# Will this change to a Trainium2 kernel pass its check?

The kernel runs 3 model parts in a row (tinyllama, hgrn, minicpm2) on the 8 cores of one Trainium2 chip. It is written with Tile and Bass and kept as a source tree under src/, which a build step joins into one file. The check builds it, runs it in the instruction-level simulator with the race detector on, and compares the outputs with a reference. The source before the change passes.

## The change

~~~diff
--- a/src/common/types.py
+++ b/src/common/types.py
@@ -1,7 +1,7 @@
 from concourse import mybir
 BF16, F32 = mybir.dt.bfloat16, mybir.dt.float32
 ALU, ACT, AX = mybir.AluOpType, mybir.ActivationFunctionType, mybir.AxisListType
-PE, SP = mybir.EngineType.PE, mybir.EngineType.SP
+PE, POOL = mybir.EngineType.PE, mybir.EngineType.Pool
 P = 128
 CORES = 8
 ALL = ("core_a", "core_b", "hbm")
--- a/src/hgrn/enter.py
+++ b/src/hgrn/enter.py
@@ -1,21 +1,21 @@
 from src.common import norms
 from src.common.exchange import ROWS
 from src.common.types import ACT
-def prepare(kit, c):
+def send(kit, c):
     nc = kit.nc
     y = kit.kept["t_y"][c]
     gy, sq = kit.take(f"h_gy{c}"), kit.take(f"h_sq0{c}")
-    nc.scalar.activation(sq[:], y[:], ACT.Square)
     for j in range(2):
         nc.vector.tensor_scalar_mul(gy[:, j, :], y[:, j, :], kit.vectors.col("h_g_a", j))
-    kit.kept["h_ready"] = (gy, sq)
-def send(kit, c):
-    (gy, sq), ss = kit.kept.pop("h_ready"), kit.take(f"h_ss0{c}")
+    nc.scalar.activation(sq[:], y[:], ACT.Square)
+    gy_all = kit.boxes.next(c)
+    kit.line.gather(gy_all, gy[:])
+    kit.kept["h_ready"] = (gy_all, sq)
+    return kit.line.last
+def send_sums(kit, c):
+    (gy_all, sq), ss = kit.kept.pop("h_ready"), kit.take(f"h_ss0{c}")
     norms.square_sums(kit, [sq[:, j, :] for j in range(2)], ss[:])
-    gy_all, ss_all = kit.boxes.next(c), kit.boxes.next_row(c)
-    kit.line.gather(gy_all, gy[:])
-    landed = kit.line.last
+    ss_all = kit.boxes.next_row(c)
     kit.line.gather(ss_all, ss[:], ROWS)
     kit.kept.setdefault("h_in", []).append((gy_all, ss_all))
-    return landed
 
--- a/src/hgrn/plan.py
+++ b/src/hgrn/plan.py
@@ -6,7 +6,7 @@
 SCRATCH = ("pre", "side", "keep", "lose", "feed")
 PLAN = [
     *weights.bufs("h_w_yuf", KT, 3 * CH, 1, "t_attend", "h_mix"),
-    Buf("h_w_o", (CT, 2 * CORES, OWN), BF16, "t_attend", "h_mix"),
+    Buf("h_w_o", (CT, 2 * CORES, OWN), BF16, "t_attend", "h_ffn"),
     *weights.bufs("h_w_gate", KT, HID, 1, "t_attend", "h_ffn"),
     *weights.bufs("h_w_up", KT, HID, 1, "t_attend", "h_ffn"),
     *weights.bufs("h_w_down", CORES * len(HID_TILES), OWN, 1, "h_project", "h_close"),
--- a/src/schedule.py
+++ b/src/schedule.py
@@ -7,7 +7,7 @@
 from src.common.kit import Kit
 from src.common.outputs import Outputs
 from src.common.stream import Stream
-from src.common.types import PE
+from src.common.types import PE, POOL
 from src.hgrn import enter as h_enter
 from src.hgrn import ffn as h_ffn
 from src.hgrn import oproj as h_oproj
@@ -35,7 +35,7 @@
         arena = Arena(sbuf, plan)
         mail = boxes.Boxes(arena)
         kit = Kit(tc, tc.nc, ins, outs, arena, Banks(psum), Stream(tc), mail, Line(tc, mail.all()))
-        with tc.manual_schedule(engines={PE}):
+        with tc.manual_schedule(engines={PE, POOL}):
             first_loads(kit)
             first_layer(kit)
             second_layer(kit)
@@ -84,25 +84,27 @@
     tail = ahead.steps()
     steps.run(tail[:1])
     steps.run(t_ffn.down(kit, 0))
-    h_enter.prepare(kit, 0)
+    landed = h_enter.send(kit, 0)
     steps.run(tail[1:2])
-    ahead.release(h_enter.send(kit, 0))
-    steps.run(tail[2:])
+    h_enter.send_sums(kit, 0)
+    steps.run(tail[2:4])
+    ahead.release(landed)
+    steps.run(tail[4:])
     push(h_ffn.down_loads(kit) + m_cache.key_loads(kit) + m_qkv.loads(kit))
     steps.run(h_project.steps(kit, 0))
     h_oproj.send(kit, 0)
     steps.run(t_ffn.down(kit, 1))
-    h_enter.prepare(kit, 1)
+    h_enter.send(kit, 1)
     h_oproj.run(kit, 0)
-    h_enter.send(kit, 1)
+    h_enter.send_sums(kit, 1)
     m_cache.turn_keys(kit, Evac(kit.nc), range(0, 4))
     steps.run(h_project.steps(kit, 1))
     h_oproj.send(kit, 1)
     push(m_cache.value_loads(kit))
+    steps.run(h_ffn.gate_up(kit, 0).steps())
+    h_oproj.run(kit, 1)
     m_setup.blanks(kit)
     m_qkv.double(kit)
-    steps.run(h_ffn.gate_up(kit, 0).steps())
-    h_oproj.run(kit, 1)
     steps.run(h_ffn.down(kit, 0))
     m_cache.turn_keys(kit, Evac(kit.nc), range(4, 12))
     steps.run(h_ffn.gate_up(kit, 1).steps())
~~~

## Review

The change moves h_enter sends earlier, widens h_w_o in src/hgrn/plan.py to h_ffn, and puts POOL under manual order in src/schedule.py. What is the order of steps in first_loads and first_layer of src/schedule.py?

~~~text
$ cat -n src/schedule.py | sed -n '1,80p'
1	from src.common import boxes, consts, outputs, steps, workspace
2	from src.common.arena import Arena
3	from src.common.banks import Banks
4	from src.common.chunks import COUNT
5	from src.common.evac import Evac
6	from src.common.exchange import Line
7	from src.common.kit import Kit
8	from src.common.outputs import Outputs
9	from src.common.stream import Stream
10	from src.common.types import PE
11	from src.hgrn import enter as h_enter
12	from src.hgrn import ffn as h_ffn
13	from src.hgrn import oproj as h_oproj
14	from src.hgrn import plan as h_plan
15	from src.hgrn import project as h_project
16	from src.hgrn import vectors as h_vectors
17	from src.minicpm2 import attention as m_attention
18	from src.minicpm2 import cache as m_cache
19	from src.minicpm2 import close as m_close
20	from src.minicpm2 import ffn as m_ffn
21	from src.minicpm2 import oproj as m_oproj
22	from src.minicpm2 import plan as m_plan
23	from src.minicpm2 import qkv as m_qkv
24	from src.minicpm2 import setup as m_setup
25	from src.tinyllama import attention as t_attention
26	from src.tinyllama import embed as t_embed
27	from src.tinyllama import ffn as t_ffn
28	from src.tinyllama import oproj as t_oproj
29	from src.tinyllama import plan as t_plan
30	from src.tinyllama import qkv as t_qkv
31	from src.tinyllama import vectors as t_vectors
32	def run(tc, ins, outs):
33	    plan = [*consts.PLAN, *workspace.PLAN, *boxes.PLAN, *outputs.PLAN, *t_plan.PLAN, *h_plan.PLAN, *m_plan.PLAN]
34	    with tc.sbuf_pool(name="arena", bufs=1) as sbuf, tc.psum_pool(name="banks", bufs=1) as psum:
35	        arena = Arena(sbuf, plan)
36	        mail = boxes.Boxes(arena)
37	        kit = Kit(tc, tc.nc, ins, outs, arena, Banks(psum), Stream(tc), mail, Line(tc, mail.all()))
38	        with tc.manual_schedule(engines={PE}):
39	            first_loads(kit)
40	            first_layer(kit)
41	            second_layer(kit)
42	            third_layer(kit)
43	def first_loads(kit):
44	    push = kit.stream.push
45	    push(t_embed.loads(kit))
46	    kit.start()
47	    t_embed.small_loads(kit)
48	    push(t_qkv.loads(kit))
49	    kit.find_core()
50	    push(t_oproj.loads(kit))
51	def first_layer(kit):
52	    push = kit.stream.push
53	    t_embed.run(kit)
54	    t_qkv.double_key(kit)
55	    t_qkv.run(kit)
56	    late = t_ffn.loads(kit)
57	    push(late[:6])
58	    t_vectors.add(kit)
59	    h_vectors.add(kit)
60	    m_setup.vectors(kit)
61	    t_attention.start(kit)
62	    t_attention.scores(kit, 0)
63	    t_attention.scores(kit, 1)
64	    t_attention.mix(kit, 0)
65	    t_attention.scores(kit, 2)
66	    t_attention.mix(kit, 1)
67	    t_oproj.send(kit, 0)
68	    t_attention.mix(kit, 2)
69	    t_oproj.send(kit, 1)
70	    kit.vectors.finish()
71	    h_project.biases(kit)
72	    m_setup.matrices(kit)
73	    for c in range(COUNT):
74	        mark = t_oproj.run(kit, c)
75	    push(late[6:] + t_ffn.down_loads(kit), after=mark)
76	    wave = t_ffn.gate_up(kit, 0).wave_steps(4)
77	    steps.run(wave[:1])
78	    push(h_project.loads(kit) + h_oproj.loads(kit) + h_ffn.loads(kit))
79	    steps.run(wave[1:])
80	def second_layer(kit):
~~~

Lines 1 to 79 of src/schedule.py gave the order of first_loads and first_layer; the body of second_layer and the stages of the buffers were not in them. What is the order of steps from line 80 on, and does any line there open or close a stage?

~~~text
$ cat -n src/schedule.py | sed -n '80,159p'
80	def second_layer(kit):
81	    push = kit.stream.push
82	    ahead = t_ffn.gate_up(kit, 1)
83	    ahead.block()
84	    tail = ahead.steps()
85	    steps.run(tail[:1])
86	    steps.run(t_ffn.down(kit, 0))
87	    h_enter.prepare(kit, 0)
88	    steps.run(tail[1:2])
89	    ahead.release(h_enter.send(kit, 0))
90	    steps.run(tail[2:])
91	    push(h_ffn.down_loads(kit) + m_cache.key_loads(kit) + m_qkv.loads(kit))
92	    steps.run(h_project.steps(kit, 0))
93	    h_oproj.send(kit, 0)
94	    steps.run(t_ffn.down(kit, 1))
95	    h_enter.prepare(kit, 1)
96	    h_oproj.run(kit, 0)
97	    h_enter.send(kit, 1)
98	    m_cache.turn_keys(kit, Evac(kit.nc), range(0, 4))
99	    steps.run(h_project.steps(kit, 1))
100	    h_oproj.send(kit, 1)
101	    push(m_cache.value_loads(kit))
102	    m_setup.blanks(kit)
103	    m_qkv.double(kit)
104	    steps.run(h_ffn.gate_up(kit, 0).steps())
105	    h_oproj.run(kit, 1)
106	    steps.run(h_ffn.down(kit, 0))
107	    m_cache.turn_keys(kit, Evac(kit.nc), range(4, 12))
108	    steps.run(h_ffn.gate_up(kit, 1).steps())
109	    push(m_oproj.loads(kit) + m_ffn.loads(kit))
110	    steps.run(h_ffn.down(kit, 1))
111	def third_layer(kit):
112	    m_qkv.enter(kit)
113	    done = Outputs(kit)
114	    toks = [[done.turn(layer, c, kit.kept[name][c]) for c in range(COUNT)] for layer, name in enumerate(("t_y", "h_y"))]
115	    m_qkv.run(kit)
116	    m_attention.scores(kit)
117	    for c in range(COUNT):
118	        for i in range(2):
119	            done.store(c, i, toks[0][c], kit.outs[0])
120	    m_attention.mix(kit)
121	    m_oproj.run(kit)
122	    for c in range(COUNT):
123	        for i in range(2):
124	            done.store(c, i, toks[1][c], kit.outs[1])
125	    m_ffn.run(kit)
126	    m_close.run(kit)
~~~

Lines 80 to 126 of src/schedule.py gave the order of second_layer and third_layer, and no line there opens or closes a stage. How does src/common/exchange.py issue a gather, and which semaphores does it use?

~~~text
$ cat -n src/common/exchange.py | sed -n '1,80p'
1	from src.common.stream import SYNC
2	from src.common.types import CORES
3	CHIP = [list(range(CORES))]
4	MOVES = 48
5	SPREAD = "R p j t -> S p R j t"
6	ROWS = "R p t -> S (R p) t"
7	class Line:
8	    def __init__(self, tc, boxes):
9	        self.tc = tc
10	        with tc.collective(replica_groups=CHIP, shared_outs=boxes, sems=MOVES, stream="line") as self.cc:
11	            self.cc.wait_entry_barrier(synchronizes=boxes)
12	            self.free = list(self.cc.sems)
13	    def gather(self, dst, src, pattern=SPREAD, after=None):
14	        sem = self.free.pop(0)
15	        inc = self.cc.remote_dma_broadcast_einops(dst, src, remote_sem=sem, repeat=pattern)
16	        if after is not None:
17	            self.tc.add_manual_dep(self.cc.last_trigger.ins, after.ins.name, SYNC, reason="the receivers' buffer is free by then")
18	        self.last = self.cc.wait_inc(sem, inc, acquire=[dst])
~~~

The schedule lines did not show how memory is placed. How does src/common/arena.py turn the stage names of a Buf into an address, and what does it check for overlap?

~~~text
$ cat -n src/common/arena.py | sed -n '1,80p'
1	from dataclasses import dataclass
2	from concourse import mybir
3	from src.common.chunks import COUNT
4	from src.common.epochs import INDEX
5	ALIGN = 64
6	LIMIT = 207 * 1024
7	SMALL = 1024
8	@dataclass(frozen=True)
9	class Buf:
10	    name: str
11	    shape: tuple
12	    dtype: object
13	    born: str
14	    dies: str
15	    @property
16	    def bytes(self):
17	        n = mybir.dt.size(self.dtype)
18	        for extent in self.shape[1:]:
19	            n *= extent
20	        return -(-n // ALIGN) * ALIGN
21	    def meets(self, other):
22	        return INDEX[self.born] <= INDEX[other.dies] and INDEX[other.born] <= INDEX[self.dies]
23	def each(name, shape, dtype, born, dies):
24	    return [Buf(f"{name}{c}", shape, dtype, born, dies) for c in range(COUNT)]
25	def fit(order):
26	    at, top, placed = {}, 0, []
27	    for b in order:
28	        spot = 0
29	        for lo, hi in sorted((at[p.name], at[p.name] + p.bytes) for p in placed if p.meets(b)):
30	            if spot + b.bytes <= lo:
31	                break
32	            spot = max(spot, hi)
33	        at[b.name] = spot
34	        top = max(top, spot + b.bytes)
35	        placed.append(b)
36	    return at, top
37	def pack(bufs, rounds=600):
38	    order = sorted(bufs, key=lambda b: (b.bytes < SMALL, INDEX[b.born] - INDEX[b.dies], -b.bytes))
39	    large = sum(b.bytes >= SMALL for b in bufs)
40	    at, top = fit(order)
41	    seed = 1
42	    for _ in range(rounds):
43	        if top <= LIMIT:
44	            break
45	        seed = (seed * 1103515245 + 12345) % 2**31
46	        i, j = seed // 7 % large, seed // 7919 % large
47	        trial = list(order)
48	        trial.insert(j, trial.pop(i))
49	        found = fit(trial)
50	        if found[1] <= top:
51	            order, (at, top) = trial, found
52	    assert top <= LIMIT, f"the plan needs {top} bytes a partition"
53	    return at
54	class Arena:
55	    def __init__(self, pool, bufs):
56	        self.pool, self.bufs, self.at = pool, {b.name: b for b in bufs}, pack(bufs)
57	        assert len(self.bufs) == len(bufs), "two buffers of one name"
58	    def take(self, name):
59	        b = self.bufs.pop(name)
60	        return self.pool.tile(list(b.shape), b.dtype, name=name, offset=self.at[name])
61	    def again(self, name):
62	        b = self.bufs[name]
63	        return self.pool.tile(list(b.shape), b.dtype, name=name, offset=self.at[name])
64	    def take_chunks(self, name, count):
65	        return [self.take(f"{name}{i}") for i in range(count)]
~~~

exchange.py pops one of 48 semaphores per gather; arena.py packs from stage intervals, limit 207 * 1024 bytes. The hazards to test: re-packed memory from h_w_o; Pool program order against gathers and memsets; the moved release. What does src/tinyllama/ffn.py build, and on which box?

~~~text
$ cat -n src/tinyllama/ffn.py | sed -n '1,80p'
1	from src.common import glu, norms
2	from src.common.stream import Load
3	from src.common.types import CORES, P
4	from src.common.weights import Weights, rows, zipped
5	from src.tinyllama.config import D, GU_PARTS, HID_TILES, KT
6	def loads(kit):
7	    kit.kept["t_w_gu"] = pair = [Weights(kit, f"t_w_{name}", KT, GU_PARTS) for name in ("gate", "up")]
8	    return zipped(*[w.loads((0, rows(kit.ins[f"tinyllama_w_{name}"]))) for w, name in zip(pair, ("gate", "up"))])
9	def down_loads(kit):
10	    kit.kept["t_w_down"] = w = Weights(kit, "t_w_down", CORES * len(HID_TILES), 2)
11	    src = kit.ins["tinyllama_w_down"].rearrange("(r n) f -> n r f", r=CORES)
12	    out = []
13	    for part, tile in enumerate(w.tiles):
14	        by_core = tile[:].rearrange("p (r i) f -> p r i f", i=len(HID_TILES))
15	        cores = slice(part * CORES // 2, (part + 1) * CORES // 2)
16	        out.append(Load(tile, tuple((by_core[0:m, :, i, :], src[lo : lo + m, cores]) for i, (lo, m) in enumerate(HID_TILES))))
17	    return out
18	def gate_up(kit, c):
19	    gx_all, ss_all = kit.kept["t_feed"][c]
20	    rstd, hid = kit.take(f"t_rstd{c}"), kit.take(f"t_hid{c}")
21	    last, m = len(HID_TILES) - 1, HID_TILES[-1][1]
22	    kit.nc.gpsimd.memset(hid[m:P, last, :], 0.0)
23	    factors = norms.Factors(kit, ss_all, kit.take(f"t_rstd_col{c}"), rstd, D)
24	    feed = [(2 * r + j, P, gx_all[:, r, j, :]) for r in range(CORES) for j in range(2)]
25	    return glu.GateUp(kit, feed, kit.kept["t_w_gu"], HID_TILES, factors, hid, box(kit))
26	def box(kit):
27	    return kit.boxes.hidden(0, len(HID_TILES))
28	def down(kit, c):
29	    y = kit.take(f"t_y{c}")
30	    kit.kept.setdefault("t_y", []).append(y)
31	    return glu.Down(kit, box(kit), kit.kept["t_w_down"], HID_TILES, kit.kept["t_x1"][c][:], y[:]).steps()
~~~

src/tinyllama/ffn.py builds a GateUp and a Down on the hid box, but did not show block and release. What do block, release and held in src/common/glu.py do to the order of gathers?

~~~text
$ cat -n src/common/glu.py | sed -n '1,80p'
1	from src.common import norms
2	from src.common.matmul import accumulate
3	from src.common.types import ACT, P
4	class GateUp:
5	    def __init__(self, kit, feed, weights, tiles, factors, hid, box):
6	        self.kit, self.feed, self.weights, self.tiles, self.factors, self.hid = kit, feed, weights, tiles, factors, hid
7	        self.box, self.after, self.held, self.blocked = box, None, [], False
8	    def steps(self):
9	        return [lambda i=i: self.tile(i) for i in range(len(self.tiles))]
10	    def wave_steps(self, parts):
11	        return [*[lambda n=n: self.wave(n, parts) for n in range(parts)], self.settle]
12	    def wave(self, n, parts):
13	        nc, t = self.kit.nc, self.hid.shape[-1]
14	        if n == 0:
15	            self.banks = [self.kit.bank("acc", [P, 2, t]) for _ in self.tiles]
16	            self.factors.sums()
17	        lo, hi = len(self.feed) * n // parts, len(self.feed) * (n + 1) // parts
18	        for ps, (first, m) in zip(self.banks, self.tiles):
19	            for at, (k, rows, x) in enumerate(self.feed[lo:hi], lo):
20	                for half, w in enumerate(self.weights):
21	                    nc.tensor.matmul(ps[0:m, half, :], w.at(k, first, m, rows), x, start=at == half == 0, stop=at == len(self.feed) - 1, skip_group_check=True)
22	        if n == 0:
23	            self.factors.spread()
24	    def settle(self):
25	        for i, ps in enumerate(self.banks):
26	            self.leave(i, ps)
27	    def tile(self, i):
28	        nc, (lo, m), t = self.kit.nc, self.tiles[i], self.hid.shape[-1]
29	        if i == 0:
30	            self.factors.sums()
31	        ps = self.kit.bank("acc", [P, 2, t])
32	        for half, w in enumerate(self.weights):
33	            accumulate(nc, ps[0:m, half, :], [(w.at(k, lo, m, rows), x) for k, rows, x in self.feed])
34	        if i == 0:
35	            self.factors.spread()
36	        self.leave(i, ps)
37	    def leave(self, i, ps):
38	        nc, m, t = self.kit.nc, self.tiles[i][1], self.hid.shape[-1]
39	        both, act = self.kit.glu_work(i)
40	        nc.vector.tensor_mul(both[0:m], ps[0:m], self.factors.out[0:m].unsqueeze(1).to_broadcast([m, 2, t]))
41	        nc.scalar.activation(act[0:m], both[0:m, 0, :], ACT.Silu)
42	        nc.vector.tensor_mul(self.hid[0:m, i, :], act[0:m], both[0:m, 1, :])
43	        if i % 2:
44	            self.held.append(i - 1)
45	            self.send()
46	    def block(self):
47	        self.blocked = True
48	    def release(self, after):
49	        self.after, self.blocked = after, False
50	        self.send()
51	    def send(self):
52	        while self.held and not self.blocked:
53	            i = self.held.pop(0)
54	            self.kit.line.gather(self.box[:, :, i : i + 2, :], self.hid[:, i : i + 2, :], after=self.after)
55	class Down:
56	    def __init__(self, kit, box, w_down, tiles, x1, out):
57	        self.kit, self.box, self.w, self.tiles, self.x1, self.out = kit, box, w_down, tiles, x1, out
58	    def steps(self):
59	        pairs = range(0, len(self.tiles), 2)
60	        return [*[lambda i=i: self.pair(i) for i in pairs], self.leave]
61	    def pair(self, first):
62	        nc, t, last = self.kit.nc, self.out.shape[-1], len(self.tiles)
63	        if first == 0:
64	            self.ps = self.kit.bank("acc", [P, 2, t])
65	        for r in range(self.box.shape[1]):
66	            for i in range(first, min(first + 2, last)):
67	                m = self.tiles[i][1]
68	                for j in range(2):
69	                    begin, end = first == r == i == j == 0, r == self.box.shape[1] - 1 and i == last - 1
70	                    lhsT = self.w.at(r * last + i, j * P, P, m)
71	                    nc.tensor.matmul(self.ps[:, j, :], lhsT, self.box[0:m, r, i, :], start=begin, stop=end, skip_group_check=True)
72	    def leave(self):
73	        self.kit.nc.vector.tensor_add(self.out, self.ps[:], self.x1)
~~~

The looks showed that block holds hid gathers until release, and that the hid gathers sent from release on carry a manual dependency on the passed instruction, if one is passed. Which buffers of src/minicpm2/plan.py are born in h_ffn, where the longer h_w_o may push them?

~~~text
$ cat -n src/minicpm2/plan.py | sed -n '1,70p'
1	from src.common import weights
2	from src.common.arena import Buf
3	from src.common.types import BF16, CORES, F32, P
4	from src.minicpm2.config import B, CACHE_PARTS, D, E, G, HEADS, HID, HID_TILES, KT, PAIRS, PAST, POS_TILES
5	ROW = PAST + 1
6	QKV = G * 2 * E + 2 * E + E
7	PLAN = [
8	    *weights.bufs("m_k_sb", B, POS_TILES * E, CACHE_PARTS, "h_project", "h_ffn"),
9	    Buf("m_v_sb", (P, B, POS_TILES * E), BF16, "h_ffn", "m_attend"),
10	    Buf("m_kT", (P, PAIRS, ROW), BF16, "h_mix", "m_attend"),
11	    Buf("m_w_once", (P, KT, (G + 2) * E), BF16, "h_mix", "h_ffn"),
12	    Buf("m_w_qkv", (P, KT, QKV), BF16, "h_ffn", "m_qkv"),
13	    Buf("m_w_o", (E, G, D), BF16, "h_ffn", "m_mix"),
14	    *weights.bufs("m_w_gate", KT, HID, 1, "h_close", "m_ffn"),
15	    *weights.bufs("m_w_up", KT, HID, 1, "h_close", "m_ffn"),
16	    Buf("m_w_down", (P, HID_TILES, D), BF16, "h_close", "m_ffn"),
17	    Buf("m_rot", (P, P), BF16, "start", "m_qkv"),
18	    Buf("m_pick", (P, E), BF16, "start", "m_mix"),
19	    Buf("m_spread", (B, HEADS), BF16, "start", "m_attend"),
20	    Buf("m_qb", (P, (PAIRS + 1) * HEADS), BF16, "h_ffn", "m_attend"),
21	    Buf("m_sq", (P, KT, B), BF16, "m_qkv", "m_ffn"),
22	    Buf("m_xg", (P, KT, B), F32, "m_qkv", "m_qkv"),
23	    Buf("m_h", (P, KT, B), BF16, "m_qkv", "m_qkv"),
24	    Buf("m_rstd_col", (B, 1), F32, "m_qkv", "m_qkv"),
25	    Buf("m_rstd", (P, B), F32, "m_qkv", "m_qkv"),
26	    Buf("m_raw", (P, G + 1, B), BF16, "m_qkv", "m_qkv"),
27	    Buf("m_v_new", (B, 2, E), BF16, "m_qkv", "m_attend"),
28	    Buf("m_v_rep", (HEADS, P), BF16, "m_qkv", "m_attend"),
29	    Buf("m_p", (HEADS, ROW), BF16, "m_attend", "m_attend"),
30	    Buf("m_top", (HEADS, 1), F32, "m_attend", "m_attend"),
31	    Buf("m_sum", (HEADS, 1), F32, "m_attend", "m_attend"),
32	    Buf("m_pT", (P, POS_TILES + 3, HEADS), BF16, "m_attend", "m_attend"),
33	    Buf("m_diag", (HEADS, 2, HEADS), BF16, "h_ffn", "m_attend"),
34	    Buf("m_halves", (P, HEADS), BF16, "m_attend", "m_mix"),
35	    Buf("m_mix", (E, B, G), BF16, "m_mix", "m_mix"),
36	    Buf("m_part", (P, KT, B), BF16, "m_mix", "m_ffn"),
37	    Buf("m_x1", (P, KT, B), F32, "m_mix", "m_close"),
38	    Buf("m_gx", (P, KT, B), BF16, "m_ffn", "m_ffn"),
39	    Buf("m_sq2", (P, KT, B), BF16, "m_ffn", "m_ffn"),
40	    Buf("m_rstd2", (B, 1), F32, "m_ffn", "m_ffn"),
41	    Buf("m_rstd_t", (P, B), F32, "m_ffn", "m_ffn"),
42	    Buf("m_both", (P, 2, HID_TILES, B), F32, "m_ffn", "m_ffn"),
43	    Buf("m_act", (P, HID_TILES, B), F32, "m_ffn", "m_ffn"),
44	    Buf("m_hid", (P, HID_TILES, B), BF16, "m_ffn", "m_ffn"),
45	    Buf("m_last", (P, KT, B), BF16, "m_ffn", "m_close"),
46	    Buf("m_y", (P, KT, B), BF16, "m_close", "end"),
47	    Buf("m_y_tok", (B, D), BF16, "m_close", "end"),
48	]
~~~

Lines 102 and 103 of src/schedule.py are moved after h_oproj.run of chunk 1. What do loads and double in src/minicpm2/qkv.py write?

~~~text
$ cat -n src/minicpm2/qkv.py | sed -n '1,70p'
1	from src.common import norms
2	from src.common.chunks import COUNT, WIDTH
3	from src.common.matmul import accumulate
4	from src.common.stream import Load
5	from src.common.types import ACT, P
6	from src.common.weights import rows
7	from src.minicpm2.config import B, D, E, G, KT, OWNERS, PAIRS, PAST, SCALE
8	Q, K = G * 2 * E, 2 * E
9	def loads(kit):
10	    kit.kept["m_w_once"] = once = kit.take("m_w_once")
11	    q, k, v = (rows(kit.ins[f"minicpm2_w_{name}"]) for name in "qkv")
12	    n = G * E
13	    return [Load(once, ((once[:, :, 0:n], q), (once[:, :, n : n + E], k), (once[:, :, n + E :], v)))]
14	def double(kit):
15	    once, w = kit.kept.pop("m_w_once"), kit.take("m_w_qkv")
16	    heads = once[:, :, 0 : (G + 1) * E].rearrange("p k (g e) -> p k g e", e=E)
17	    twice = w[:, :, 0 : Q + K].rearrange("p k (g d e) -> p k g d e", g=G + 1, d=2)
18	    for d in range(2):
19	        kit.nc.gpsimd.tensor_copy(twice[:, :, :, d, :], heads)
20	    kit.nc.gpsimd.tensor_copy(w[:, :, Q + K :], once[:, :, (G + 1) * E :])
21	    kit.kept["m_w_qkv"] = w
22	def enter(kit):
23	    x = kit.boxes.next(COUNT - 1, B)
24	    kit.line.gather(x, kit.kept["h_y"][COUNT - 1][:, :, WIDTH - B : WIDTH])
25	    kit.kept["m_x"] = x[:, 0:OWNERS].rearrange("p r j t -> p (r j) t")
26	def run(kit):
27	    nc = kit.nc
28	    x, w = kit.kept["m_x"], kit.kept.pop("m_w_qkv")
29	    rot = kit.kept["m_mats"][0]
30	    sq, xg, h, rstd = (kit.take(f"m_{name}") for name in ("sq", "xg", "h", "rstd"))
31	    nc.scalar.activation(sq[:], x, ACT.Square)
32	    ps = kit.bank("acc", [B, 1])
33	    accumulate(nc, ps[:], [(sq[:, k, :], kit.consts.ones_col[:]) for k in range(KT)])
34	    nc.vector.tensor_mul(xg[:], x, kit.vectors.cols_of("m_g_a", KT).unsqueeze(2).to_broadcast([P, KT, B]))
35	    col = kit.take("m_rstd_col")
36	    norms.finish(kit, col[:], ps[:], 1.0 / D)
37	    norms.spread(kit, col[:], rstd[:])
38	    nc.vector.tensor_mul(h[:], xg[:], rstd[:].unsqueeze(1).to_broadcast([P, KT, B]))
39	    raw, turned = kit.take("m_raw"), kit.bank("acc", [P, G + 1, B])
40	    ps = kit.bank("acc", [P, G + 1, B])
41	    for g in range(G + 1):
42	        accumulate(nc, ps[:, g, :], [(w[:, k, g * P : (g + 1) * P], h[:, k, :]) for k in range(KT)])
43	    nc.scalar.mul(raw[:, 0:G, :], ps[:, 0:G, :], SCALE)
44	    nc.vector.tensor_copy(raw[:, G, :], ps[:, G, :])
45	    nc.tensor.matmul(turned[:], rot[:], raw[:], start=True, stop=True)
46	    place(kit, turned)
47	    values(kit, h, w)
48	def place(kit, turned):
49	    nc, qb, kT = kit.nc, kit.kept["m_qb"], kit.kept["m_kT"]
50	    slots = qb[:].rearrange("p (i s) -> p i s", s=2 * G * (PAIRS + 1))
51	    for half in range(2):
52	        part = slice(E * half, E * half + E)
53	        src = turned[part].rearrange("p g (i d) -> p d i g", d=2)[:, half]
54	        nc.vector.tensor_copy(slots[part, :, G * half : G * half + G], src[:, :, 0:G])
55	        nc.vector.tensor_copy(kT[part, :, PAST], src[:, :, G])
56	def values(kit, h, w):
57	    nc = kit.nc
58	    v_new, v_rep = kit.take("m_v_new"), kit.take("m_v_rep")
59	    ps = kit.bank("acc", [B, E])
60	    accumulate(nc, ps[:], [(h[:, k, :], w[:, k, Q + K :]) for k in range(KT)])
61	    nc.scalar.copy(v_new[:], ps[:].unsqueeze(1).to_broadcast([B, 2, E]))
62	    rep = kit.bank("acc", [v_rep.shape[0], P])
63	    nc.tensor.matmul(rep[:], kit.kept["m_mats"][2][:], v_new[:], start=True, stop=True)
64	    nc.scalar.copy(v_rep[:], rep[:])
65	    kit.kept["m_v_rep"] = v_rep
~~~

The collective's engine has not been shown by src/common/exchange.py. Where in lib/concourse are remote_dma_broadcast_einops, wait_inc, last_trigger and wait_entry_barrier defined?

~~~text
$ grep -rnE 'def (remote_dma_broadcast_einops|wait_inc|wait_entry_barrier|last_trigger|collective|manual_schedule)|last_trigger' lib/concourse
(library or docs, not printed)
~~~

The grep hits put wait_inc at line 727 of lib/concourse/tile.py. On which engine does wait_inc run?

~~~text
$ cat -n lib/concourse/tile.py | sed -n '705,784p'
(library or docs, not printed)
~~~

The grep hits gave the broadcast at lib/concourse/tile.py line 952. On which engine is its trigger issued?

~~~text
$ cat -n lib/concourse/tile.py | sed -n '950,1025p'
(library or docs, not printed)
~~~

Broadcasts are issued by gpsimd. The reader of h_w_o was not seen. What do send and run in src/hgrn/oproj.py take and read?

~~~text
$ cat -n src/hgrn/oproj.py | sed -n '1,40p'
1	from src.common import norms
2	from src.common.exchange import ROWS
3	from src.common.matmul import accumulate
4	from src.common.stream import Load
5	from src.common.types import ACT, ALU, CORES, P
6	from src.common.weights import rows
7	from src.hgrn.config import CT, D, OWN
8	def loads(kit):
9	    kit.kept["h_w_o"] = w = kit.take("h_w_o")
10	    src = kit.ins["hgrn_w_o"][:, kit.own_clipped(OWN, D)]
11	    return [Load(w, ((w[:], rows(src, CT)),))]
12	def send(kit, c):
13	    got = kit.boxes.next(c)[0:CT]
14	    kit.line.gather(got, kit.kept["h_mixT"][c][:])
15	    kit.kept.setdefault("h_mix_all", []).append(got)
16	def run(kit, c):
17	    nc = kit.nc
18	    w, mix, y = kit.kept["h_w_o"], kit.kept["h_mix_all"][c], kit.kept["t_y"][c]
19	    t = mix.shape[-1]
20	    ps = kit.bank("acc", [P, 2, t])
21	    x1, sq, gx, ss = (kit.take(f"h_{name}{c}") for name in ("x1", "sq", "gx", "ss"))
22	    for j in range(2):
23	        accumulate(nc, ps[:, j, :], [(w[:, 2 * r + i, j * P : (j + 1) * P], mix[:, r, i, :]) for r in range(CORES) for i in range(2)])
24	    for j in range(2):
25	        nc.vector.scalar_tensor_tensor(x1[:, j, :], ps[:, j, :], kit.vectors.col("h_b_o", j), y[:, j, :], ALU.add, ALU.add)
26	        nc.vector.tensor_scalar_mul(gx[:, j, :], x1[:, j, :], kit.vectors.col("h_g_m", j))
27	    nc.scalar.activation(sq[:], x1[:], ACT.Square)
28	    gx_all, ss_all = kit.boxes.next(c), kit.boxes.next_row(c)
29	    kit.line.gather(gx_all, gx[:])
30	    norms.square_sums(kit, [sq[:, j, :] for j in range(2)], ss[:])
31	    kit.line.gather(ss_all, ss[:], ROWS)
32	    kit.kept.setdefault("h_x1", []).append(x1)
33	    kit.kept.setdefault("h_feed", []).append((gx_all, ss_all))
~~~

h_oproj.run reads h_w_o in PE matmuls. Among what stays unread are src/common/kit.py, the embedding code, and the internals of manual_schedule. Does the changed kernel build, run free of races, and match?

## Verdict

1. The gy gather moves earlier, release moves after tail[2:4], Pool follows source order, h_w_o lives through h_ffn, blanks and double follow h_oproj.run(kit, 1).
2. Exchange: release still passes the gy wait; gy needs y, the result of t_ffn.down(kit, 0), so every peer has read the hid box (glu.py 54, 71-73). Tiles 1 and 3 hold two pairs, sent at release, before down(kit, 1).
3. Semaphores: the number of gathers is unchanged, and each pops its own (exchange.py 14).
4. Pool order weighs most. Before, blanks and double stood ahead of h_oproj.run(kit, 1), which reads h_w_o (oproj.py 23); an h_ffn tile on those bytes would make an in-order Pool wait for a matmul whose later gathers stand behind. Now both follow it, and h_w_o now meets the h_ffn tiles in the sense of arena.py 22, so it shares no bytes with them.
5. Memory: h_w_o is added to the bytes live at h_ffn, under the limit of 211968. First fit likely finds room; fragmentation was not computed exactly, so this is weighed as open but small.
6. Also open: kit.py, embedding code and manual_schedule internals were not read; a Pool cycle there is unlikely.
7. Result: likely passes.

Forecast: passes.

## The check

~~~text
tile_stack_tinyllama_hgrn_minicpm2.py: 46 modules, 1445 lines
Relative error of output 0 in the simulator: 4.725e-03
Relative error of output 1 in the simulator: 6.317e-03
Relative error of output 2 in the simulator: 6.108e-03
1 passed
~~~

## What the pass rests on

The check answered with 1 passed and relative errors of 4.725e-03, 6.317e-03 and 6.108e-03. The pass does not show which order carries it. The wait for the landed gy is a candidate, since the change moved both its gather and its release. Does the race detector object when the sends of t_hid1, the held ones and the later one, lose that wait alone?

h_enter.send(kit, 0) returns the wait for all gy of chunk 0. release passes it to the gathers of t_hid1, so a core overwrites hid_box on its peers after each peer has sent gy, which is computed from the result of t_ffn.down(kit, 0). Pool order on the sender shows that its own gy is ready, not that a peer is done. Without the wait a chunk 1 gather can write hid_box while a peer's down(kit, 0) matmuls read it, and the race detector should report a data race.

~~~diff
--- a/src/schedule.py
+++ b/src/schedule.py
@@ -88,7 +88,7 @@
     steps.run(tail[1:2])
     h_enter.send_sums(kit, 0)
     steps.run(tail[2:4])
-    ahead.release(landed)
+    ahead.release(None)
     steps.run(tail[4:])
     push(h_ffn.down_loads(kit) + m_cache.key_loads(kit) + m_qkv.loads(kit))
     steps.run(h_project.steps(kit, 0))
~~~

The kernel likely builds, and the run stops with a data race (RaceCondition) on hid_box, between a remote write of chunk 1 hidden values and a peer's PE matmul read of chunk 0 in t_ffn.down.

~~~text
tile_stack_tinyllama_hgrn_minicpm2.py: 46 modules, 1445 lines
E   concourse.bass_interp.WorkerRaceCondition: Worker process crashed during simulation: 1 (exit code 1), 2 (exit code 1), 3 (exit code 1), 4 (exit code 1), 6 (exit code 1), 8 (exit code 1)
E   Worker 1 raised bass_rust.RaceCondition: Multi-core race on hid_box_108: prior op issued by core 0, current op issued by core 2 (detected on core 0)
E   WRITE(hid_box_108) without proper synchronization with prior op READ(hid_box_108) which is core 0 PE instruction #1059, but this WRITE is only synchronized with core 0 PE instructions through #973.
E   Prior Instruction I-1128 :  PE Matmult out=[dt.float32@acc64_1118_set+192:[[384, 128], [1, 192]]] in=[dt.bfloat16@hid_box_108_set+2304:[[12288, 128], [1, 192]], dt.bfloat16@t_w_down.0_769_set+3200:[[6144, 128], [1, 128]]] start_tensor_calc=False stop_tensor_calc=False tile_size=(128, 128) tile_position=(0, 0) ldweights=False  layer=timed_kernel
E   Current Instruction I-1344 :  PL RemoteDMABroadcastHostgenTriggerAnt wait:S[DVE_88]>=113 out=[dt.bfloat16@hid_box_108_set:[[12288, 128], [1152, 8], [1, 384]]] in=[dt.bfloat16@t_hid1_1067_set:[[1152, 128], [1, 384]]] contiguous_bytes=768 remote_sem=136 remote_sem_name=collective_11_88 local_sem_update=SyncUpdate(sync_type='semaphore', id=173, ant_name='DMAHOSTGEN0_88', update_mode='sem-add-imm', update_value=16, update_reg=None) src_stride_d=0 src_stride_i=262144 src_stride_j=0 dst_stride_s=2304 dst_stride_i=262144 dst_stride_j=0 dim_i=128 dim_j=1 dst_shared=False cce=0 cce_dtype=0 replica_group_size=8 port_peer_only=False  layer=timed_kernel
E   Prior READ AP: PhysicalAccessPattern(ap=[[12288, 128], [1, 192]], offset=2304, dtype=dt.bfloat16, dynamic_ap_info=None, memref='hid_box_108', memsetref='hid_box_108_set', shape_register=None, bass_ap=None)
E   Current WRITE AP: PhysicalAccessPattern(ap=[[12288, 128], [1, 384]], offset=2304, dtype=dt.bfloat16, dynamic_ap_info=None, memref='hid_box_108', memsetref='hid_box_108_set', shape_register=None, bass_ap=None)
E   Shadow view of prior READ:983
E   Shadow view of current WRITE:962
E   Prior Instruction Traceback:
E     File "test_sim_stack_tinyllama_hgrn_minicpm2.py", line 1161, in test_tile_stack_tinyllama_hgrn_minicpm2
E       _rtest()
E     File "test_sim_stack_tinyllama_hgrn_minicpm2.py", line 867, in test_tile_stack_tinyllama_hgrn_minicpm2
E       _ret = tile_stack_tinyllama_hgrn_minicpm2_kernel(tc, ins, outs)
E     File "src/main.py:8, in tile_stack_tinyllama_hgrn_minicpm2_kernel
E       schedule__run(tc, ins, outs)
E     File "src/schedule.py:41, in schedule__run
E       schedule__second_layer(kit)
E     File "src/schedule.py:86, in schedule__second_layer
E       common_steps__run(tinyllama_ffn__down(kit, 0))
E     File "src/common/steps.py:3, in common_steps__run
E       step()
E     File "src/common/glu.py:60, in <lambda>
E       return [*[lambda i=i: self.pair(i) for i in pairs], self.leave]
E     File "src/common/glu.py:71, in pair
E       nc.tensor.matmul(self.ps[:, j, :], lhsT, self.box[0:m, r, i, :], start=begin, stop=end, skip_group_check=True)
E   Current Instruction Traceback:
E     File "test_sim_stack_tinyllama_hgrn_minicpm2.py", line 1161, in test_tile_stack_tinyllama_hgrn_minicpm2
E       _rtest()
E     File "test_sim_stack_tinyllama_hgrn_minicpm2.py", line 867, in test_tile_stack_tinyllama_hgrn_minicpm2
E       _ret = tile_stack_tinyllama_hgrn_minicpm2_kernel(tc, ins, outs)
E     File "src/main.py:8, in tile_stack_tinyllama_hgrn_minicpm2_kernel
E       schedule__run(tc, ins, outs)
E     File "src/schedule.py:41, in schedule__run
E       schedule__second_layer(kit)
E     File "src/schedule.py:91, in schedule__second_layer
E       ahead.release(None)
E     File "src/common/glu.py:50, in release
E       self.send()
E     File "src/common/glu.py:54, in send
...
E       trigger = self.tc.nc.gpsimd.remote_dma_broadcast_einops(
E     File "concourse/bass.py", line 830, in remote_dma_broadcast_einops
E   (The other workers' errors are in this exception's `raised`, and on stderr.)
1 failed
~~~

## Why

In src/schedule.py, ahead.release(landed) passes the wait for the gy gather of chunk 0 to the gathers of t_hid1, the held ones and the later one (src/common/glu.py, lines 48 to 54). That gy is computed from the result of t_ffn.down(kit, 0), whose matmuls read hid_box. With release(None) the run ended in a RaceCondition: a chunk 1 gather issued by core 2 wrote hid_box on core 0, unordered with a PE read in t_ffn.down(kit, 0). With the wait, the changed kernel passed. The runs do not isolate the Pool order, the longer life of h_w_o, or the later blanks and double.

To carry away: before the change and in the version that passed, the t_hid1 gathers into hid_box followed the landed gy of chunk 0; without that wait, the changed kernel raced.

Read before the verdict: src/schedule.py:1-80, src/schedule.py:80-159, src/common/exchange.py:1-80, src/common/arena.py:1-80, src/tinyllama/ffn.py:1-80, src/common/glu.py:1-80, src/minicpm2/plan.py:1-70, src/minicpm2/qkv.py:1-70, lib/concourse/tile.py:705-784, lib/concourse/tile.py:950-1025, src/hgrn/oproj.py:1-40.
